# Will this change to a Trainium2 kernel pass its check?

The kernel runs 3 model parts in a row (gptneo, difft, gpt2xl) on the 8 cores of one Trainium2 chip. It is written with Tile and Bass and kept as a source tree under src/, which a build step joins into one file. The check builds it, runs it in the instruction-level simulator with the race detector on, and compares the outputs with a reference. The source before the change passes.

## The change

~~~diff
--- a/src/common/exchange.py
+++ b/src/common/exchange.py
@@ -4,7 +4,7 @@
     def __init__(self, mesh, name, tiles):
         self.mesh, self.name, self.tiles, self.waited, self.arrived = mesh, name, tiles, False, {}
         ctx = mesh.ctx
-        self.ready = ctx.tc.alloc_semaphore(f"ready_{name}")
+        self.ready = ctx.tc.alloc_semaphore(f"ready_{name}", fresh=True)
         local, done = mesh.sent(), {}
         with ctx.tc.tile_critical(name=f"open_{name}", done=done):
             signal = ctx.nc.gpsimd.remote_sem_update_broadcast(self.ready, local, release=[t[:] for t in tiles], bir_kernel_barrier=GROUPS if mesh.first else None)
@@ -13,7 +13,7 @@
         mesh.first = False
     def _send(self, piece, send, **pattern):
         ctx, tile = self.mesh.ctx, self.tiles[piece]
-        arrived, local, done = ctx.tc.alloc_semaphore(f"got_{self.name}_{piece}"), self.mesh.sent(), {}
+        arrived, local, done = ctx.tc.alloc_semaphore(f"got_{self.name}_{piece}", fresh=True), self.mesh.sent(), {}
         with ctx.tc.tile_critical(name=f"send_{self.name}_{piece}", done=done):
             if not self.waited:
                 ctx.nc.gpsimd.wait_ge(self.ready, self.all_ready)
--- a/src/schedule.py
+++ b/src/schedule.py
@@ -74,4 +74,7 @@
     with ctx.tc.manual_schedule():
         for _, phase in PHASES:
             phase(ctx)
+    never = ctx.tc.alloc_semaphore("never")
+    with ctx.tc.tile_critical():
+        ctx.nc.sync.wait_ge(never, 1)
 
~~~

## Review

The change adds fresh=True to two semaphore allocations in src/common/exchange.py and a closing wait on a new semaphore named never in src/schedule.py. This look opens the exchange file: who waits on the ready and got semaphores, and to what counts?

~~~text
$ cat -n src/common/exchange.py | sed -n '1,70p'
1	from src.common.types import GROUPS
2	SENT_RING = 8
3	class Exchange:
4	    def __init__(self, mesh, name, tiles):
5	        self.mesh, self.name, self.tiles, self.waited, self.arrived = mesh, name, tiles, False, {}
6	        ctx = mesh.ctx
7	        self.ready = ctx.tc.alloc_semaphore(f"ready_{name}")
8	        local, done = mesh.sent(), {}
9	        with ctx.tc.tile_critical(name=f"open_{name}", done=done):
10	            signal = ctx.nc.gpsimd.remote_sem_update_broadcast(self.ready, local, release=[t[:] for t in tiles], bir_kernel_barrier=GROUPS if mesh.first else None)
11	            done[(local, signal.ins.local_sem_inc())] = [t[:] for t in tiles]
12	        self.all_ready = signal.ins.remote_sem_inc()
13	        mesh.first = False
14	    def _send(self, piece, send, **pattern):
15	        ctx, tile = self.mesh.ctx, self.tiles[piece]
16	        arrived, local, done = ctx.tc.alloc_semaphore(f"got_{self.name}_{piece}"), self.mesh.sent(), {}
17	        with ctx.tc.tile_critical(name=f"send_{self.name}_{piece}", done=done):
18	            if not self.waited:
19	                ctx.nc.gpsimd.wait_ge(self.ready, self.all_ready)
20	            go = ctx.nc.gpsimd.remote_dma_broadcast_einops(tile[:], send, arrived, local, **pattern)
21	            done[(local, go.ins.local_sem_inc())] = [tile[:], send]
22	        self.waited, self.arrived[piece] = True, (arrived, go.ins.remote_sem_inc())
23	    def wait(self, engine, piece):
24	        if piece in self.arrived:
25	            (sem, count), here, tile = self.arrived.pop(piece), self.mesh.sent(), self.tiles[piece][:]
26	            with self.mesh.ctx.tc.tile_critical(name=f"wait_{self.name}_{piece}", done={(here, 1): [tile]}):
27	                engine.clobber_nop([engine.lower_ap(tile)])
28	                engine.wait_ge(sem, count).then_inc(here, 1)
29	    def scatter(self, piece, send):
30	        self._send(piece, send, rearrange="R p S f -> S p R f")
31	    def gather(self, piece, send):
32	        self._send(piece, send, repeat="R p f -> S p R f")
33	class Mesh:
34	    def __init__(self, ctx):
35	        self.ctx, self.first, self.count = ctx, True, 0
36	        self.ring = [ctx.tc.alloc_semaphore(f"sent_{i}") for i in range(SENT_RING)]
37	    def sent(self):
38	        self.count += 1
39	        return self.ring[self.count % SENT_RING]
40	    def open(self, name, tiles):
41	        return Exchange(self, name.replace(".", "_"), tiles)
42	def gather_dram(ctx, recv, send, stream=None):
43	    with ctx.tc.collective(replica_groups=GROUPS, shared_outs=[recv], sems=1, stream=stream) as cc:
44	        (arrived,) = cc.sems
45	        count = cc.remote_dma_broadcast_einops(recv, send, remote_sem=arrived, repeat="R p f -> S R p f")
46	        cc.wait_inc(arrived, count, acquire=[recv])
~~~

The exchange file showed gpsimd waiting on ready for all_ready and an engine waiting on arrived for count, both absolute waits on allocated semaphores, with fresh currently absent. This look asks where src/schedule.py opens its manual schedule and what comes before and after its loop.

~~~text
$ cat -n src/schedule.py | sed -n '1,80p'
1	from src.common import consts
2	from src.common.order import chain, run, weave
3	from src.difft import attn as d_attn, ffn as d_ffn, finish as d_finish, load as d_load, oproj as d_oproj, qkv as d_qkv
4	from src.gpt2xl import attn as x_attn, ffn as x_ffn, load as x_load, oproj as x_oproj, qkv as x_qkv
5	from src.gptneo import attn as g_attn, ffn as g_ffn, finish as g_finish, load as g_load, oproj as g_oproj, qkv as g_qkv
6	def start(c):
7	    g_load.rows(c)
8	    consts.make(c)
9	    g_load.columns(c)
10	    g_load.weights(c)
11	    g_qkv.layer_norm(c)
12	    g_load.more_columns(c)
13	    run(g_load.residual(c))
14	    d_load.small(c)
15	    x_load.small(c)
16	def g_qa(c):
17	    run(g_qkv.qkv(c, "a"))
18	def g_qb(c):
19	    weave(g_qkv.qkv(c, "b"), (chain(g_attn.attention(c, "a"), g_oproj.project(c, "a")), 1, 1.2))
20	def g_ob(c):
21	    run(g_attn.attention(c, "b"))
22	    weave(g_oproj.project(c, "b"), (g_oproj.middle(c, "a"), 1, 2))
23	def g_fa(c):
24	    weave(chain(g_ffn.up(c, "a"), g_ffn.down(c, "a")), (g_oproj.middle(c, "b"), 10, 3))
25	def g_ub(c):
26	    d_load.weights1(c)
27	    weave(g_ffn.up(c, "b"), (g_finish.finish(c, "a"), 6, 2))
28	def g_db(c):
29	    d_load.weights2(c)
30	    weave(g_ffn.down(c, "b"), (chain(d_qkv.qkv(c, "a"), d_attn.attention(c, "a"), d_oproj.project(c, "a")), 1, 1.2))
31	def d_fa(c):
32	    weave(x_load.keys(c), (d_oproj.middle(c, "a"), 3, 3))
33	    weave(chain(d_ffn.up(c, "a"), d_ffn.down(c, "a")), (g_finish.finish(c, "b"), 8, 3))
34	def d_qb(c):
35	    x_load.weights1(c)
36	    weave(d_qkv.qkv(c, "b"), (x_first(c), 3, 1))
37	def x_first(c):
38	    yield from d_finish.finish(c, "a")
39	    yield from x_qkv.first_norm(c)
40	    yield True
41	    yield from d_finish.out(c, "a")
42	def d_ab(c):
43	    x_load.values(c)
44	    weave(chain(d_attn.attention(c, "b"), d_oproj.project(c, "b")), (x_qkv.qkv(c), 1, 0.5))
45	def x_a(c):
46	    x_load.weights2(c)
47	    weave(chain(x_attn.attention(c), x_oproj.project(c)), (d_oproj.middle(c, "b"), 9, 3))
48	def d_fb(c):
49	    x_load.weights3(c)
50	    weave(chain(d_ffn.up(c, "b"), d_ffn.down(c, "b")), (x_oproj.middle(c), 4, 3))
51	def x_f(c):
52	    run(x_ffn.up(c), x_ffn.down(c))
53	def end(c):
54	    run(d_finish.finish(c, "b"), d_finish.out(c, "b"))
55	    x_ffn.finish(c)
56	PHASES = [
57	    ("load", lambda c: start(c)),
58	    ("g.qa", lambda c: g_qa(c)),
59	    ("g.qb", lambda c: g_qb(c)),
60	    ("g.ob", lambda c: g_ob(c)),
61	    ("g.fa", lambda c: g_fa(c)),
62	    ("g.ub", lambda c: g_ub(c)),
63	    ("g.db", lambda c: g_db(c)),
64	    ("d.fa", lambda c: d_fa(c)),
65	    ("d.qb", lambda c: d_qb(c)),
66	    ("d.ab", lambda c: d_ab(c)),
67	    ("x.a", lambda c: x_a(c)),
68	    ("d.fb", lambda c: d_fb(c)),
69	    ("x.f", lambda c: x_f(c)),
70	    ("end", lambda c: end(c)),
71	]
72	ORDER = [name for name, _ in PHASES]
73	def trace(ctx):
74	    with ctx.tc.manual_schedule():
75	        for _, phase in PHASES:
76	            phase(ctx)
~~~

The schedule file showed the loop over PHASES inside manual_schedule, ending at line 76, so the new wait on sync is placed after that block. The question now is where alloc_semaphore and its fresh argument are defined in lib/concourse.

~~~text
$ grep -rnE 'alloc_semaphore|fresh' lib/concourse
(library or docs, not printed)
~~~

The place of the wait after the manual schedule was settled by the earlier lines of src/schedule.py. This search over the whole of src/ asks which lines allocate semaphores or use the fresh argument, and which lines free or clear them.

~~~text
$ grep -rnE 'alloc_semaphore|fresh|free_semaphore|sem_clear|tile_critical|collective\(' src
src/common/stream.py:5:        self.ctx, self.sems, self.next = ctx, [ctx.tc.alloc_semaphore(f"stream_{i}") for i in range(RING)], 0
src/common/stream.py:9:        with tc.tile_critical(name=f"load_{self.next}", done={(sem, 16 * len(pieces)): [tile[:]]}):
src/common/exchange.py:7:        self.ready = ctx.tc.alloc_semaphore(f"ready_{name}")
src/common/exchange.py:9:        with ctx.tc.tile_critical(name=f"open_{name}", done=done):
src/common/exchange.py:16:        arrived, local, done = ctx.tc.alloc_semaphore(f"got_{self.name}_{piece}"), self.mesh.sent(), {}
src/common/exchange.py:17:        with ctx.tc.tile_critical(name=f"send_{self.name}_{piece}", done=done):
src/common/exchange.py:26:            with self.mesh.ctx.tc.tile_critical(name=f"wait_{self.name}_{piece}", done={(here, 1): [tile]}):
src/common/exchange.py:36:        self.ring = [ctx.tc.alloc_semaphore(f"sent_{i}") for i in range(SENT_RING)]
src/common/exchange.py:43:    with ctx.tc.collective(replica_groups=GROUPS, shared_outs=[recv], sems=1, stream=stream) as cc:
~~~

In lib/concourse the search pointed to tile_rust.pyi lines 734 to 749, and in src/ the allocations printed are stream line 5 and exchange lines 7, 16 and 36, with no freeing or clearing line. This look asks what a fresh id is, when it is refused, and what the plain form does.

~~~text
$ cat -n lib/concourse/tile_rust.pyi | sed -n '690,765p'
(library or docs, not printed)
~~~

The stub showed that a plain id may be one freed by an earlier kernel of the context, a fresh id avoids the poison set, and a semaphore is cleared at the close of the context, or earlier by free_semaphores in a critical section. Hazards named: never is met by no increment; an id is shared; a fresh id runs out; the bare critical section is refused. Where is trace called?

~~~text
$ grep -rnE 'trace\(|schedule|TileContext|tile_context|ORDER' src
src/main.py:2:from src import schedule
src/main.py:12:    last = schedule.ORDER[-1]
src/main.py:15:        ctx.open(stack, buffers, schedule.ORDER)
src/main.py:16:        schedule.trace(ctx)
src/schedule.py:72:ORDER = [name for name, _ in PHASES]
src/schedule.py:73:def trace(ctx):
src/schedule.py:74:    with ctx.tc.manual_schedule():
~~~

The stub left open what a critical section without a done argument does. This search in docs/ asks which pages name tile_critical, a deadlock, or the fresh argument.

~~~text
$ grep -rnE 'tile_critical|deadlock|fresh|alloc_semaphore' docs
(library or docs, not printed)
~~~

The searches showed main.py line 16 as the call site and the Tile page's critical sections from line 118. This look asks of that page what a section without done does.

~~~text
$ cat -n docs/trainium-docs/programming-models/02-tile.md | sed -n '114,180p'
(library or docs, not printed)
~~~

The searches showed that src/main.py line 16 calls schedule.trace. This look asks what main.py does before and after that call.

~~~text
$ cat -n src/main.py | sed -n '1,40p'
1	from contextlib import ExitStack
2	from src import schedule
3	from src.common import consts
4	from src.common.ctx import Ctx
5	from src.difft import config as difft
6	from src.gpt2xl import config as gpt2xl
7	from src.gptneo import config as gptneo
8	def input_shard_spec():
9	    return {**gptneo.SHARDS, **difft.SHARDS, **gpt2xl.SHARDS}
10	def tile_stack_gptneo_difft_gpt2xl_kernel(tc, ins, outs):
11	    ctx = Ctx(tc, ins, outs)
12	    last = schedule.ORDER[-1]
13	    buffers = {**gptneo.BUFFERS, **difft.BUFFERS, **gpt2xl.BUFFERS, **{n: (size, "load", last) for n, size in consts.BUFFERS.items()}}
14	    with ExitStack() as stack:
15	        ctx.open(stack, buffers, schedule.ORDER)
16	        schedule.trace(ctx)
~~~

The Tile page left open how the simulator ends a wait that no increment meets. This search asks which lines of bass_interp.py name a deadlock, a stall or a hang.

~~~text
$ grep -rnE '[Dd]eadlock|stuck|hang|never (be )?satisf|unmet' lib/concourse/bass_interp.py
(library or docs, not printed)
~~~

The search of bass_interp.py pointed to lines 3045 to 3124 for the end of a stalled run. This look asks under what condition those lines count a worker as deadlocked.

~~~text
$ cat -n lib/concourse/bass_interp.py | sed -n '3070,3140p'
(library or docs, not printed)
~~~

The bass_interp.py lines showed that a worker reports a deadlock when it still has blocked events once no more work is expected, provided that no worker has crashed. The question is whether the changed kernel stops at the wait.

## Verdict

1. The change draws ready (exchange.py line 7) and got (line 16) with fresh=True, and after the manual_schedule block of schedule.py (lines 74-76) makes nc.sync wait for never >= 1.
2. Fresh ids: counts and waits at lines 12, 19, 22 and 28 are unchanged. tile_rust.pyi lines 742-747 say that a fresh id lies outside the poison set. Exhaustion stays open: by lines 745-747 a fresh semaphore can use up one id more, if it passes over freed ids that no later kernel takes.
3. Bare section: the Tile page, lines 118-131, shows the form without done. By default Sync waits at the entry at least for the kinds of earlier scheduled work that line 120 lists, then in the body.
4. Count of never: the change adds no increment. The alloc_semaphore calls of src/ before the change are stream.py line 5 and exchange.py lines 7, 16 and 36, and the collective at exchange.py line 43 supplies one more semaphore; no line of the search frees or clears an id. An id shared with a live handle or a collective slot is open in the lines read, and unlikely.
5. The risk that weighs most: nothing traced later can increment never. Sync likely stays blocked on each core; bass_interp.py lines 3111-3126 then report a deadlock, if no worker has crashed. A refusal of the wait at build time is one remaining alternative.

Forecast: deadlock.

## The check

~~~text
tile_stack_gptneo_difft_gpt2xl.py: 38 modules, 1268 lines
E   concourse.bass_interp.DeadlockException: Deadlock detected!
Core 0 deadlocked waiting for Sem198 (never), sem=0 is_ge 1 in I-5195
Core 0 deadlocked waiting for Sem97 (barrier_Pool_Activation_PE_DVE_SP_release), sem=0 is_ge 1 in I-9384
Core 0 deadlocked waiting for Sem97 (barrier_Pool_Activation_PE_DVE_SP_release), sem=0 is_ge 1 in I-9382
Core 0 deadlocked waiting for Sem97 (barrier_Pool_Activation_PE_DVE_SP_release), sem=0 is_ge 1 in I-9380
Core 0 deadlocked waiting for Sem96 (barrier_Pool_Activation_PE_DVE_SP_gather), sem=3 is_ge 4 in I-9388
(cores stuck: [0, 1, 2, 3, 4, 5, 6, 7]; every core's waits and its program are in check.log)
1 failed
~~~

## Finding the cause

The run answered that the changed kernel deadlocks: core 0 waits for Sem198 (never), sem=0 is_ge 1 in I-5195, while four other engines wait on the closing barrier. This look asks how the closing lines of src/schedule.py now stand, so that a patch can copy them exactly.

~~~text
$ cat -n src/schedule.py | sed -n '70,80p'
70	    ("end", lambda c: end(c)),
71	]
72	ORDER = [name for name, _ in PHASES]
73	def trace(ctx):
74	    with ctx.tc.manual_schedule():
75	        for _, phase in PHASES:
76	            phase(ctx)
77	    never = ctx.tc.alloc_semaphore("never")
78	    with ctx.tc.tile_critical():
79	        ctx.nc.sync.wait_ge(never, 1)
~~~

The run named never with a count of 0 on the waiting core. This search over src/ asks which lines mention never, and whether any of them increments it.

~~~text
$ grep -rnE never src
src/schedule.py:77:    never = ctx.tc.alloc_semaphore("never")
src/schedule.py:79:        ctx.nc.sync.wait_ge(never, 1)
~~~

The grep over src/ showed never on lines 77 and 79 of schedule.py, the allocation and the wait, and no increment. This patch removes the allocation, the section and the wait, and leaves fresh=True in exchange.py. Does the check then pass, with the fresh ids in place?

The message names Sem198 (never), sem=0 is_ge 1 in I-5195, on core 0, and lists cores 0 to 7 as stuck. Line 77 of src/schedule.py allocates never, and line 79 makes nc.sync wait until it reaches 1. The grep over the whole of src/ shows never on those two lines only, so nothing increments it and the count stays 0. The sync engine likely never reaches the closing barrier: its gather semaphore, Sem96 (barrier_Pool_Activation_PE_DVE_SP_gather), stands at 3 where 4 is awaited, and three waits on the release, Sem97, stay at 0. The section added after the manual_schedule block set this off; the fresh=True arguments in src/common/exchange.py are not named by the message.

~~~diff
--- a/src/schedule.py
+++ b/src/schedule.py
@@ -74,7 +74,4 @@
     with ctx.tc.manual_schedule():
         for _, phase in PHASES:
             phase(ctx)
-    never = ctx.tc.alloc_semaphore("never")
-    with ctx.tc.tile_critical():
-        ctx.nc.sync.wait_ge(never, 1)
 
~~~

The check likely passes: without the wait on never, sync can reach the closing barrier, and the ready and got semaphores keep their counts under fresh=True. The risk that remains is that a fresh id behaves otherwise than the plain one in a way the deadlocked run did not reach.

~~~text
tile_stack_gptneo_difft_gpt2xl.py: 38 modules, 1265 lines
Relative error of output 0 in the simulator: 4.373e-03
Relative error of output 1 in the simulator: 6.222e-03
Relative error of output 2 in the simulator: 7.378e-03
1 passed
~~~

## Why

In src/schedule.py the change allocates the semaphore never after the manual_schedule block and makes nc.sync wait until it reaches 1, while the search of src/ shows never on just the allocation and the wait. Nothing increments it: the run stopped with core 0 waiting for Sem198 (never), sem=0 is_ge 1, and all eight cores stuck. Removing the allocation, the section and the wait together, with fresh=True left in src/common/exchange.py, made the check pass, which bears this out; no run removed the wait alone. In these runs, the kernel with a wait on a semaphore that nothing in src/ increments deadlocked, and the kernel without that wait passed, with plain ready and got semaphores before the change and with fresh ones after the patch.

Read before the verdict: src/common/exchange.py:1-70, src/schedule.py:1-80, lib/concourse/tile_rust.pyi:690-765, docs/trainium-docs/programming-models/02-tile.md:114-180, src/main.py:1-40, lib/concourse/bass_interp.py:3070-3140.
